# Will this change to a Trainium2 kernel pass its check?

The kernel runs 3 model parts in a row (bertb, ebf, cerebras) on the 8 cores of one Trainium2 chip. It is written with Tile and Bass and kept as a source tree under src/, which a build step joins into one file. The check builds it, runs it in the instruction-level simulator with the race detector on, and compares the outputs with a reference. The source before the change passes.

## The change

~~~diff
--- a/src/bertb/attend.py
+++ b/src/bertb/attend.py
@@ -1,6 +1,7 @@
 from src.bertb import project
-from src.bertb.config import SEG0, T
+from src.bertb.config import LOC, SEG0, T
 from src.bertb.project import windows
+from src.common import exchange
 from src.common.types import ACT, ALU, AX
 CHUNKS = (("a", 0, 256), ("a", 256, 512), ("a", 768, 512), ("b", 256, 480), ("b", 0, 256))
 N_KEY = T // 128
@@ -30,9 +31,9 @@
     nc, att = k.nc, k.s.att
     m, g = units(c)[u][1], unit0(c) + u
     nc.vector.wait_ge(att["mx"], 2 * g + 2)
-    if g >= 4:
-        nc.vector.wait_ge(att["rw"], g - 3)
-    nc.vector.tensor_reduce(k.t["nm"][0:m, g % 4 : g % 4 + 1], k.t["pm"][0:m, 2 * g % 8 : 2 * g % 8 + 2], AX.X, ALU.max, negate=True).then_inc(att["nm"], 1)
+    if g >= 8:
+        nc.vector.wait_ge(att["rw"], g - 7)
+    nc.vector.tensor_reduce(k.t["nm"][0:m, g % 8 : g % 8 + 1], k.t["pm"][0:m, 2 * g % 8 : 2 * g % 8 + 2], AX.X, ALU.max, negate=True).then_inc(att["nm"], 1)
 def turn(k, c, u):
     nc, att = k.nc, k.s.att
     m, g = units(c)[u][1], unit0(c) + u
@@ -40,7 +41,7 @@
     if u == 0 and c >= 2:
         nc.tensor.wait_ge(att["mv"], c - 1)
     row = k.arena.bank(mix_bank(c), 1, m, 128 * u, row0=64)
-    nc.tensor.matmul(row, k.t["nm"][0:m, g % 4 : g % 4 + 1], k.t["ident"][0:m, 0:m], start=True, stop=True).then_inc(att["rw"], 1)
+    nc.tensor.matmul(row, k.t["nm"][0:m, g % 8 : g % 8 + 1], k.t["ident"][0:m, 0:m], start=True, stop=True).then_inc(att["rw"], 1)
 def row_copy(k, c):
     head, q0, nq = CHUNKS[c]
     k.nc.scalar.wait_ge(k.s.att["rw"], unit0(c + 1))
@@ -101,11 +102,16 @@
             by = lambda ap: ap.rearrange("p (g r q) -> p g r q", g=3, r=8)
         op = nc.vector.tensor_tensor(out, by(num), by(t["kept"][:, half, 0:nq]), ALU.mult)
     op.then_inc(att["mv"], 1)
+HALVES = [(c, u, half) for c in range(len(CHUNKS)) for u in range(len(units(c))) for half in range(2)]
+EARLY = 8
+def step(j):
+    return (j - EARLY) * 27 // 20 if j < 28 else 2 * j - 28
 def ahead(c, i):
-    u = len(units(c))
-    if i < 8:
-        return [(score, c, j // 2, j % 2) for j in range(2 * u) if 8 * j // (2 * u) == i]
-    return [(turn, c, j) for j in range(u) if (j == u - 1) == (i == 9)]
+    out = [(score, *HALVES[j]) for j in range(EARLY, len(HALVES)) if step(j) == N_KEY * c + i]
+    if i >= 8 and c + 1 < len(CHUNKS):
+        u = len(units(c + 1))
+        out += [(turn, c + 1, j) for j in range(u) if (j == u - 1) == (i == 9)]
+    return out
 def run(k, item):
     item[0](k, *item[1:])
     if item[0] is score and item[3] == 1:
@@ -119,14 +125,15 @@
     nc.scalar.wait_ge(s.pe, n.pe)
     nc.vector.wait_ge(s.pe, n.pe)
     nc.vector.memset(k.t["mixa"][:, T:], 0.0)
-    for u in range(2):
-        run(k, (score, 0, u, 0))
-        run(k, (score, 0, u, 1))
-        project.values(k, n, u)
+    for c in range(3):
+        for half in HALVES[2 * c : 2 * c + 2]:
+            run(k, (score, *half))
+        project.values(k, n, c)
     turn(k, 0, 0)
     turn(k, 0, 1)
     row_copy(k, 0)
-    project.values(k, n, 2)
+    for half in HALVES[6:EARLY]:
+        run(k, (score, *half))
     nc.tensor.wait_ge(s.act, n.act + 3)
     n = n._replace(pe=n.pe + 3, act=n.act + 3)
     for c in range(len(CHUNKS)):
@@ -137,7 +144,7 @@
             if i == 1 and c:
                 inverse(k, n, c - 1)
                 mix(k, n, c - 1)
-            for item in ahead(c + 1, i) if c + 1 < len(CHUNKS) else ():
+            for item in ahead(c, i):
                 run(k, item)
             product(k, c, i)
             if i + 2 < N_KEY:
@@ -147,7 +154,7 @@
     inverse(k, n, c)
     mix(k, n, c)
     return n._replace(act=n.act + 2 * len(CHUNKS), dve=n.dve + 4)
-def windows_of_a(k, n):
+def send_a(k, n):
     nc, s, t = k.nc, k.s, k.t
     nc.gpsimd.wait_ge(s.att["mv"], 3)
     nc.gpsimd.wait_ge(s.pool, n.pool)
@@ -155,5 +162,13 @@
     nc.gpsimd.tensor_copy(send[:, :, 0:64], t["mixa"][:, 0:SEG0].rearrange("p (r q) -> p r q", r=8)).then_inc(s.pool, 1)
     segs = windows(t["mixa"], SEG0 - 4, 40).rearrange("p (g r) q -> p g r q", g=3)
     nc.gpsimd.tensor_copy(send[:, :, 64:].rearrange("p r (g q) -> p g r q", g=3), segs).then_inc(s.pool, 1)
+    nc.gpsimd.wait_ge(s.pool, n.pool + 2)
+    scatter(k, slice(0, 64), "mix0a")
     return n._replace(pool=n.pool + 2)
+def send_b(k):
+    k.nc.gpsimd.wait_ge(k.s.att["mv"], len(CHUNKS))
+    scatter(k, slice(64, 128), "mix0b")
+def scatter(k, rows, sem):
+    t = k.t
+    exchange.scatter(k, t["recv"][rows, :, 0:LOC], t["send"][rows].rearrange("p r q -> p (r q)"), sem, "R p (S f) -> S p R f")
 
--- a/src/bertb/config.py
+++ b/src/bertb/config.py
@@ -10,6 +10,7 @@
 SEG0 = 512
 LOC = 64 + SEGS * WIN
 TILES = ((0, 64), (64, 120))
+WIDE = 64 + 128
 HALF = LOC // 2
 EPS = 1e-5
 
--- a/src/bertb/ffn.py
+++ b/src/bertb/ffn.py
@@ -1,11 +1,16 @@
-from src.bertb.config import D, EPS, LOC, TILES
+from src.bertb.config import D, EPS, LOC, TILES, WIDE
 from src.bertb.plan import B_DOWN, B_O
 from src.common import norm, stream, transpose
 from src.common.types import ACT, ALU
 from src.common.vec import column
 ORDER = (1, 0)
+COLS = {0: slice(0, 64), 1: slice(64, WIDE)}
 def pair(k, bank, m):
     return k.arena.bank(bank, m, 1024).rearrange("p (b x) -> p b x", b=2)[:, :, 0:384]
+def pads(k, n):
+    for name in ("recv", "x1T", "hidT"):
+        k.nc.gpsimd.memset(k.t[name][:, :, LOC:], 0.0).then_inc(k.s.pool, 1)
+    return n._replace(pool=n.pool + 3)
 def halves(ap):
     return ap.rearrange("p (b x) -> p b x", b=2)
 def project(k, n):
@@ -15,20 +20,22 @@
     nc.tensor.wait_ge(s.first["rows0"], 32)
     nc.tensor.wait_ge(s.att["mx"], 2 * 16)
     for i in ORDER:
-        m = TILES[i][1]
+        m = (64, 128)[i]
         for b in range(2):
             ps = pair(k, 2 * i, m)[:, b]
-            nc.tensor.matmul(ps, t["ident"][0:m, 0:m], t["own"][0:m, i, 384 * b : 384 * b + 384], start=True, stop=False)
+            nc.tensor.matmul(ps, t["ident"][0 : TILES[i][1], 0:m], t["own"][0 : TILES[i][1], i, 384 * b : 384 * b + 384], start=True, stop=False)
             nc.tensor.matmul(ps, t["ones"][0:1, 0:m], t["rows0"][0:1, B_O + 384 * b : B_O + 384 * b + 384], start=False, stop=False)
     for w in wo:
         stream.arrived(nc.tensor, s, w)
-    nc.tensor.wait_ge(s.rx["mix0"], 16)
+    nc.tensor.wait_ge(s.rx["mix0a"], 16)
+    nc.tensor.wait_ge(s.rx["mix0b"], 16)
+    nc.tensor.wait_ge(s.pool, n.pool)
     for i in ORDER:
-        first, m = TILES[i]
+        m = (64, 128)[i]
         for r in range(8):
             for b in range(2):
                 op = nc.tensor.matmul(
-                    pair(k, 2 * i, m)[:, b], t["recv"][:, r, first : first + m], wo[r % 2].tensor[:, r // 2, 384 * b : 384 * b + 384], start=False, stop=r == 7
+                    pair(k, 2 * i, m)[:, b], t["recv"][:, r, COLS[i]], wo[r % 2].tensor[:, r // 2, 384 * b : 384 * b + 384], start=False, stop=r == 7
                 )
         op.then_inc(s.pe, 1)
     return n._replace(pe=n.pe + 2)
@@ -66,21 +73,21 @@
             nc.tensor.wait_ge(s.act, n.act + h - 3)
         ps = k.arena.bank(h % 4, 128, LOC)
         for c in range(6):
-            op = nc.tensor.matmul(ps, w.tensor[:, c, 128 * (h % 6) : 128 * (h % 6) + 128], t["x1T"][:, c, :], start=c == 0, stop=c == 5)
+            op = nc.tensor.matmul(ps, w.tensor[:, c, 128 * (h % 6) : 128 * (h % 6) + 128], t["x1T"][:, c, 0:LOC], start=c == 0, stop=c == 5)
         op.then_inc(s.pe, 1)
         nc.scalar.wait_ge(s.pe, n.pe + h + 1)
         bias = t["vec"][:, column("bertb_b_up") + h : column("bertb_b_up") + h + 1]
-        nc.scalar.activation(out=t["hidT"][:, h, :], in_=ps, func=ACT.Gelu_apprx_tanh, bias=bias).then_inc(s.act, 1)
+        nc.scalar.activation(out=t["hidT"][:, h, 0:LOC], in_=ps, func=ACT.Gelu_apprx_tanh, bias=bias).then_inc(s.act, 1)
     return n._replace(pe=n.pe + 24, act=n.act + 24)
 def down(k, n):
     nc, s, t = k.nc, k.s, k.t
     for i in ORDER:
-        first, m = TILES[i]
+        m = (64, 128)[i]
         for b in range(2):
             ps = pair(k, 4 + 2 * i, m)[:, b]
             nc.tensor.matmul(ps, t["ones"][0:1, 0:m], t["rows0"][0:1, B_DOWN + 384 * b : B_DOWN + 384 * b + 384], start=True, stop=False)
             for c in range(3):
-                x1 = t["x1T"][:, 3 * b + c, first : first + m]
+                x1 = t["x1T"][:, 3 * b + c, COLS[i]]
                 nc.tensor.matmul(ps[:, 128 * c : 128 * c + 128], x1, t["ident"][:], start=False, stop=False)
     for h in range(24):
         w = k.u[f"bertb_down{h // 6}"]
@@ -88,10 +95,10 @@
             stream.arrived(nc.tensor, s, w)
         nc.tensor.wait_ge(s.act, n.act + h + 1)
         for i in ORDER:
-            first, m = TILES[i]
+            m = (64, 128)[i]
             for b in range(2):
                 op = nc.tensor.matmul(
-                    pair(k, 4 + 2 * i, m)[:, b], t["hidT"][:, h, first : first + m], w.tensor[:, h % 6, 384 * b : 384 * b + 384], start=False, stop=h == 23
+                    pair(k, 4 + 2 * i, m)[:, b], t["hidT"][:, h, COLS[i]], w.tensor[:, h % 6, 384 * b : 384 * b + 384], start=False, stop=h == 23
                 )
             if h == 23 or (h % 6 == 5 and i == ORDER[1]):
                 op.then_inc(s.pe, 1)
@@ -100,7 +107,7 @@
     nc, s, t = k.nc, k.s, k.t
     m = TILES[i][1]
     col = lambda c: t["stat"][0:m, 16 * i + c : 16 * i + c + 1]
-    ps, tmp = pair(k, 4 + 2 * i, m), t["tmp"][0:m, i, :]
+    ps, tmp = pair(k, 4 + 2 * i, m), t[f"tmp{i}"][0:m, :]
     nc.vector.wait_ge(s.first["bcast"], 32)
     nc.vector.wait_ge(s.pe, pe)
     norm.stats(nc, s, n.dve, n.pool, ps, t["stat"], m, 16 * i, EPS, t["par"], shift=False)
--- a/src/bertb/plan.py
+++ b/src/bertb/plan.py
@@ -1,5 +1,5 @@
 from concourse import bass
-from src.bertb.config import D, HALF, LOC, T
+from src.bertb.config import D, HALF, LOC, T, WIDE
 from src.common import arena as A
 from src.common.stream import Unit, by_chunks
 from src.common.types import BF16, F32
@@ -15,8 +15,8 @@
         ("qbn", [64, PAD], BF16, 50016),
         ("qb", [128, 8 * HALF], BF16, 52608),
         ("vab", [128, 10, 2, 128], BF16, 54080),
-        ("recv", [128, 8, LOC], BF16, 59200),
-        ("rows0", [1, 2112], BF16, 62144),
+        ("recv", [128, 8, WIDE], BF16, 59200),
+        ("rows0", [1, 2112], BF16, 62272),
         ("own", [120, 2, D], BF16, 67136),
         ("gm_bm", [120, 2, D], BF16, 70208),
         ("pm", [128, 8], F32, 73280),
@@ -32,9 +32,10 @@
     ]
     ffn = [
         ("zhat", [120, 2, D], BF16, 15360),
-        ("x1T", [128, 6, LOC], BF16, 18432),
-        ("hidT", [128, 24, LOC], BF16, 20640),
-        ("tmp", [120, 2, D], F32, 29472),
+        ("x1T", [128, 6, WIDE], BF16, 18432),
+        ("hidT", [128, 24, WIDE], BF16, 20736),
+        ("tmp0", [120, D], F32, 15360),
+        ("tmp1", [120, D], F32, 29952),
     ]
     return A.table(arena, A.WORK, A.END, first + over_xs + ffn)
 PE_PROJECT, PE_VEC, PE_ATTEND, PE_OUT, PE_NORM, PE_UP, PE_DOWN, PE_END = 0, 16, 19, 22, 24, 28, 52, 57
--- a/src/cerebras/plan.py
+++ b/src/cerebras/plan.py
@@ -24,7 +24,7 @@
             ("qb_raw", [128, T], BF16, 12448),
             ("qb2", [128, 128], BF16, 12960),
             ("vc", [128, 2, T], BF16, 13216),
-            ("mask", [128, 3, T], BF16, 28320),
+            ("mask", [128, 3, T], BF16, 28448),
             ("prob2", [128, 3, T], BF16, 14240),
             ("prob2T", [128, 3, 2, 128], BF16, 15776),
             ("mix_own", [128, 384], BF16, 17312),
--- a/src/common/consts.py
+++ b/src/common/consts.py
@@ -6,7 +6,7 @@
         arena, A.CONST, A.DIAG,
         [
             ("ident", [128, 128], BF16, 0),
-            ("flip", [128, 120], BF16, 256),
+            ("flip", [128, 128], BF16, 256),
             ("ones", [128, 512], BF16, 512),
             ("vec", [128, 384], F32, 1536),
             ("vec_rows", [128, 3, 128], BF16, 3072),
@@ -26,7 +26,7 @@
     nc.gpsimd.memset(t["ident"][:], 0.0).then_inc(s.pool, 1)
     nc.gpsimd.memset(t["flip"][:], 0.0).then_inc(s.pool, 1)
     nc.gpsimd.wait_ge(s.pool, n.pool + 2)
-    for name, base, step, width in (("ident", 0, -1, 128), ("flip", -119, 1, 120)):
+    for name, base, step, width in (("ident", 0, -1, 128), ("flip", -119, 1, 128)):
         nc.gpsimd.affine_select(
             out=t[name][:], in_=t[name][:], compare_op=ALU.not_equal, fill=1.0, base=base, pattern=[[step, width]], channel_multiplier=1
         ).then_inc(s.pool, 1)
--- a/src/common/sems.py
+++ b/src/common/sems.py
@@ -13,7 +13,7 @@
     sent: object
     done: object
 ATT = ("sc", "mx", "nm", "rw", "rc", "st", "ex", "av", "mv")
-RX = ("mix0", "key0", "key1", "val0", "val1", "hand", "seg2", "mix2a", "mix2b", "row2a", "row2b", "sum2a", "sum2b", "out0", "out1", "out2a", "out2b")
+RX = ("mix0a", "mix0b", "key0", "key1", "val0", "val1", "hand", "seg2", "mix2a", "mix2b", "row2a", "row2b", "sum2a", "sum2b", "out0", "out1", "out2a", "out2b")
 FIRST = ("pid", "wk", "wq", "wv", "x0", "x1", "x2", "x3", "x4", "vec", "row", "rows0", "xpad", "own", "bcast", "pbpad", "row1", "row2", "vec2", "xs2", "ebf_bias0", "ebf_bias1")
 def alloc(tc):
     new = tc.alloc_semaphore
--- a/src/ebf/attend.py
+++ b/src/ebf/attend.py
@@ -13,7 +13,7 @@
         stream.arrived(nc.tensor, s, bias)
     if h >= 2:
         nc.tensor.wait_ge(att["ex"], ATT["ex"] + h - 1)
-    ps = k.arena.bank(2 * (h % 2), LOC, 768)
+    ps = k.arena.bank(2 * (h % 2), 128, 768)
     for g in range(3):
         window = bias.tensor[:, h % 6, 256 * g : 256 * g + 256].rearrange("p (r a i) -> p a r i", r=8, a=2)
         op = accumulate(nc, ps[:, 256 * g : 256 * g + 256], [(t["flip"][0:LOC, :], window)], start=g != 1, stop=False)
@@ -26,7 +26,7 @@
         op = accumulate(nc, ps[:, 256 * g : 256 * g + 256], [(rows_of(t["qT"], h)[:, h // 2, :], keys)], start=False, stop=g != 0)
     op.then_inc(att["sc"], 1)
     nc.vector.wait_ge(att["sc"], ATT["sc"] + h + 1)
-    nc.vector.tensor_reduce(t["max_sum"][:, h : h + 1], ps, AX.X, ALU.max, negate=True).then_inc(att["nm"], 1)
+    nc.vector.tensor_reduce(t["max_sum"][:, h : h + 1], ps[0:LOC], AX.X, ALU.max, negate=True).then_inc(att["nm"], 1)
 def exponential(k, n, h):
     nc, att, t = k.nc, k.s.att, k.t
     nc.scalar.wait_ge(att["nm"], ATT["nm"] + h + 1)
--- a/src/ebf/hand.py
+++ b/src/ebf/hand.py
@@ -4,7 +4,7 @@
 def emit(k, n):
     nc, s, t = k.nc, k.s, k.t
     m, x = 32, t["y1"][0:32, :]
-    nc.gpsimd.wait_ge(s.tx, 80)
+    nc.gpsimd.wait_ge(s.tx, 96)
     nc.gpsimd.wait_ge(s.dve, n.dve)
     nc.gpsimd.wait_ge(s.act, n.act)
     exchange.gather(k, k.dram["y1_all"][:, :], x, "seg2", "R p f -> S (R p) f")
--- a/src/ebf/merge.py
+++ b/src/ebf/merge.py
@@ -43,22 +43,23 @@
     nc.tensor.wait_ge(s.dve, n.dve)
     nc.tensor.wait_ge(s.act, n.act)
     for b in range(2):
-        ps = pair(k.arena, 4, OWN)[:, b]
+        ps = pair(k.arena, 4, 128)[:, b]
         part = slice(384 * b, 384 * b + 384)
         accumulate(nc, ps, [(t["sel"][:], t["y0"][0:LOC, 1, part])], stop=False)
-        accumulate(nc, ps, [(t["ones"][0:1, 0:OWN], t["rows1"][0:1, B_MERGE + 384 * b : B_MERGE + 384 * b + 384])], start=False, stop=False)
+        accumulate(nc, ps, [(t["ones"][0:1, 0:128], t["rows1"][0:1, B_MERGE + 384 * b : B_MERGE + 384 * b + 384])], start=False, stop=False)
     for g in range(3):
         for c in range(4 * g, 4 * g + 4):
             x = t["pairT"][:, c, :].rearrange("p (g q) -> p g q", g=3)
             op = accumulate(nc, k.arena.bank(g, 128, OWN, OWN * (c % 4)), [(t["dg3"][:, c, j, :], x[:, :, j : j + 32]) for j in range(3)])
         op.then_inc(s.pe, 1)
-        out = t["mT"][:, 4 * g : 4 * g + 4, :].rearrange("p c q -> p (c q)")
+        out = t["mT"][:, 4 * g : 4 * g + 4, 0:OWN]
         if g % 2:
             nc.scalar.wait_ge(s.pe, n.pe + g + 1)
-            nc.scalar.copy(out, k.arena.bank(g, 128, 4 * OWN)).then_inc(s.act, 1)
+            nc.scalar.copy(out, k.arena.bank(g, 128, 4 * OWN).rearrange("p (c q) -> p c q", c=4)).then_inc(s.act, 1)
         else:
             nc.vector.wait_ge(s.pe, n.pe + g + 1)
-            nc.vector.tensor_copy(out, k.arena.bank(g, 128, 4 * OWN)).then_inc(s.dve, 1)
+            nc.vector.tensor_copy(out, k.arena.bank(g, 128, 4 * OWN).rearrange("p (c q) -> p c q", c=4)).then_inc(s.dve, 1)
+    nc.tensor.wait_ge(s.pool, n.pool)
     for i in range(2):
         stream.arrived(nc.tensor, s, k.u[f"ebf_merge{i}"])
     for c in range(12):
@@ -66,7 +67,7 @@
             nc.tensor.wait_ge(s.act if c == 4 else s.dve, n.act + 1 if c == 4 else n.dve + 1 + c // 8)
         w = k.u[f"ebf_merge{c // 6}"].tensor[:, c % 6]
         for b in range(2):
-            op = accumulate(nc, pair(k.arena, 4, OWN)[:, b], [(t["mT"][:, c, :], w[:, 384 * b : 384 * b + 384])], start=False, stop=c == 11)
+            op = accumulate(nc, pair(k.arena, 4, 128)[:, b], [(t["mT"][:, c, :], w[:, 384 * b : 384 * b + 384])], start=False, stop=c == 11)
     op.then_inc(s.pe, 1)
     return n._replace(pe=n.pe + 4, dve=n.dve + 2, act=n.act + 1)
 
--- a/src/ebf/mlp.py
+++ b/src/ebf/mlp.py
@@ -35,22 +35,22 @@
         ps = k.arena.bank(h % 4, 128, OWN)
         accumulate(nc, ps, [(w.tensor[:, c, 128 * (h % 6) : 128 * (h % 6) + 128], t["h2T"][:, c, :]) for c in range(6)]).then_inc(s.pe, 1)
         nc.scalar.wait_ge(s.pe, n.pe + h + 1)
-        nc.scalar.activation(out=t["hid1T"][:, h, :], in_=ps, func=ACT.Silu, bias=bias[h]).then_inc(s.act, 1)
+        nc.scalar.activation(out=t["hid1T"][:, h, 0:OWN], in_=ps, func=ACT.Silu, bias=bias[h]).then_inc(s.act, 1)
     return n._replace(pe=n.pe + 12, act=n.act + 12)
 def down(k, n):
     nc, s, t = k.nc, k.s, k.t
     for b in range(2):
-        ps = pair(k.arena, 6, OWN)[:, b]
+        ps = pair(k.arena, 6, 128)[:, b]
         part = slice(384 * b, 384 * b + 384)
-        accumulate(nc, ps, [(t["ident"][0:OWN, 0:OWN], t["x2"][:, part])], stop=False)
-        accumulate(nc, ps, [(t["ones"][0:1, 0:OWN], t["rows1"][0:1, B_DOWN + 384 * b : B_DOWN + 384 * b + 384])], start=False, stop=False)
+        accumulate(nc, ps, [(t["ident"][0:OWN, :], t["x2"][:, part])], stop=False)
+        accumulate(nc, ps, [(t["ones"][0:1, 0:128], t["rows1"][0:1, B_DOWN + 384 * b : B_DOWN + 384 * b + 384])], start=False, stop=False)
     for h in range(12):
         w = k.u[f"ebf_down{h // 6}"]
         if h % 6 == 0:
             stream.arrived(nc.tensor, s, w)
         nc.tensor.wait_ge(s.act, n.act + h + 1)
         for b in range(2):
-            op = accumulate(nc, pair(k.arena, 6, OWN)[:, b], [(t["hid1T"][:, h, :], w.tensor[:, h % 6, 384 * b : 384 * b + 384])], start=False, stop=h == 11)
+            op = accumulate(nc, pair(k.arena, 6, 128)[:, b], [(t["hid1T"][:, h, :], w.tensor[:, h % 6, 384 * b : 384 * b + 384])], start=False, stop=h == 11)
     op.then_inc(s.pe, 1)
     n = n._replace(pe=n.pe + 12, act=n.act + 12)
     nc.vector.wait_ge(s.pe, n.pe + 1)
--- a/src/ebf/plan.py
+++ b/src/ebf/plan.py
@@ -36,7 +36,7 @@
             ("diag_g", [LOC, LOC], F32, 27840),
             ("gated", [128, 12, MID], BF16, 22112),
             ("pairT", [128, 12, MID], BF16, 24576),
-            ("mT", [128, 12, OWN], BF16, 15392),
+            ("mT", [128, 12, 128], BF16, 15392),
             ("ones_f", [128, 128], F32, 27328),
             ("prob", [128, 2, D], BF16, 29344),
             ("probT", [128, 2, 6, 128], BF16, 32416),
@@ -47,16 +47,16 @@
             ("hgT", [128, 6, LOC], BF16, 57056),
             ("key_own", [128, 6, OWN], BF16, 58496),
             ("value_own", [OWN, D], BF16, 59648),
-            ("qT", [128, 6, LOC], BF16, 61184),
+            ("qT", [128, 6, 128], BF16, 61184),
             ("x2", [OWN, D], BF16, 65792),
             ("xhat2", [OWN, D], BF16, 67328),
             ("h2T", [128, 6, OWN], BF16, 68864),
-            ("hid1T", [128, 12, OWN], BF16, 70016),
+            ("hid1T", [128, 12, 128], BF16, 18464),
             ("y1", [OWN, D], BF16, 61184),
             ("hand_all", [128, 8, 6, 32], BF16, 62720),
-            ("max_sum", [LOC, 24], F32, 27232),
-            ("sel", [LOC, OWN], BF16, 27040),
-            ("ha_own", [128, 6, OWN], BF16, 68864),
+            ("max_sum", [LOC, 24], F32, 28320),
+            ("sel", [LOC, 128], BF16, 27040),
+            ("ha_own", [128, 6, 128], BF16, 68672),
             ("xhat3", [32, D], BF16, 54080),
             ("hand_own", [128, 6, 32], BF16, 58496),
         ],
--- a/src/ebf/project.py
+++ b/src/ebf/project.py
@@ -29,12 +29,13 @@
     w = k.u["ebf_v"]
     stream.arrived(nc.tensor, s, w)
     nc.tensor.wait_ge(s.first["row1"], 48)
-    nc.vector.tensor_copy(t["ha_own"][:].rearrange("p c (g q) -> p c g q", g=3), t["haT"][:].rearrange("p c (g q) -> p c g q", g=3)[:, :, :, 4:36]).then_inc(s.dve, 1)
+    nc.vector.tensor_copy(t["ha_own"][:, :, 0:OWN].rearrange("p c (g q) -> p c g q", g=3), t["haT"][:].rearrange("p c (g q) -> p c g q", g=3)[:, :, :, 4:36]).then_inc(s.dve, 1)
     nc.tensor.wait_ge(s.dve, n.dve + 1)
+    nc.tensor.wait_ge(s.pool, n.pool)
     for b in range(2):
-        ps = pair(k.arena, 6, OWN)[:, b]
+        ps = pair(k.arena, 6, 128)[:, b]
         part = slice(384 * b, 384 * b + 384)
-        accumulate(nc, ps, [(t["ones"][0:1, 0:OWN], t["rows1"][0:1, B_V + 384 * b : B_V + 384 * b + 384])], stop=False)
+        accumulate(nc, ps, [(t["ones"][0:1, 0:128], t["rows1"][0:1, B_V + 384 * b : B_V + 384 * b + 384])], stop=False)
         accumulate(nc, ps, [(t["ha_own"][:, c, :], w.tensor[:, c, part]) for c in range(6)], start=False).then_inc(s.pe, 1)
     nc.vector.wait_ge(s.pe, n.pe + 1)
     nc.vector.tensor_copy(t["value_own"][:, 0:384], pair(k.arena, 6, OWN)[:, 0]).then_inc(s.dve, 1)
@@ -43,7 +44,7 @@
     return n._replace(pe=n.pe + 2, dve=n.dve + 2, act=n.act + 1)
 def send(k, n):
     nc, s, t = k.nc, k.s, k.t
-    nc.gpsimd.wait_ge(s.tx, 16)
+    nc.gpsimd.wait_ge(s.tx, 32)
     for i in range(2):
         nc.gpsimd.wait_ge(s.dve, n.dve - 3 + i)
         nc.gpsimd.wait_ge(s.act, n.act - 3 + 2 * i)
@@ -66,6 +67,6 @@
         ps = k.arena.bank(6 + m % 2, 128, LOC)
         accumulate(nc, ps, [(w.tensor[:, c, 128 * m : 128 * m + 128], t["haT"][:, c, :]) for c in range(6)]).then_inc(s.pe, 1)
         nc.scalar.wait_ge(s.pe, n.pe + m + 1)
-        nc.scalar.activation(out=t["qT"][:, m, :], in_=ps, func=ACT.Identity, bias=bias[m], scale=0.125).then_inc(s.act, 1)
+        nc.scalar.activation(out=t["qT"][:, m, 0:LOC], in_=ps, func=ACT.Identity, bias=bias[m], scale=0.125).then_inc(s.act, 1)
     return n._replace(pe=n.pe + 6, act=n.act + 6)
 
--- a/src/ebf/taps.py
+++ b/src/ebf/taps.py
@@ -1,6 +1,6 @@
 from src.common.types import ALU
 from src.common.vec import column
-from src.ebf.config import LOC, own
+from src.ebf.config import LOC, OWN, own
 def gate(k, n):
     k.nc.gpsimd.wait_ge(k.s.dve, n.dve)
     k.nc.gpsimd.wait_ge(k.s.pool, n.pool)
@@ -16,7 +16,15 @@
     return n._replace(pool=n.pool + 13)
 def select(k, n):
     k.nc.gpsimd.memset(k.t["ones_f"][:], 1.0).then_inc(k.s.pool, 1)
-    k.nc.gpsimd.tensor_copy(k.t["sel"][:].rearrange("p (g q) -> p g q", g=3), own(k.t["ident"][0:LOC, 0:LOC])).then_inc(k.s.pool, 1)
+    for name, first in (("sel", OWN), ("ha_own", OWN), ("qT", LOC)):
+        k.nc.gpsimd.memset(k.t[name][..., first:], 0.0).then_inc(k.s.pool, 1)
+    k.nc.gpsimd.wait_ge(k.s.pool, n.pool + 4)
+    k.nc.gpsimd.tensor_copy(k.t["sel"][:, 0:OWN].rearrange("p (g q) -> p g q", g=3), own(k.t["ident"][0:LOC, 0:LOC])).then_inc(k.s.pool, 1)
+    return n._replace(pool=n.pool + 5)
+def late_pads(k, n):
+    k.nc.gpsimd.wait_ge(k.s.dve, n.dve)
+    for name in ("mT", "hid1T"):
+        k.nc.gpsimd.memset(k.t[name][:, :, OWN:], 0.0).then_inc(k.s.pool, 1)
     return n._replace(pool=n.pool + 2)
 def diagonals(k, out, first, taps):
     t, shape = k.t, [128, taps, 128]
--- a/src/schedule.py
+++ b/src/schedule.py
@@ -55,10 +55,9 @@
     n = vec.transpose(nc, s, n, k.arena, t["vec_rows"], t["ident"], t["vec"], 0)
     n = taps.gate(k, n)
     n = attend.emit(k, n)
-    n = attend.windows_of_a(k, n)
-    nc.gpsimd.wait_ge(s.att["mv"], len(attend.CHUNKS))
-    nc.gpsimd.wait_ge(s.pool, n.pool)
-    exchange.scatter(k, t["recv"][:], t["send"][:].rearrange("p r q -> p (r q)"), "mix0", "R p (S f) -> S p R f")
+    n = attend.send_a(k, n)
+    attend.send_b(k)
+    n = ffn.pads(k, n)
     n = taps.merge(k, n)
     n = ffn.project(k, n)
     nc.sync.wait_ge(s.pe, n.pe)
@@ -79,6 +78,7 @@
     output.send(k, n)
     n = gate.up(k, n)
     n = gate.scale(k, n)
+    n = taps.late_pads(k, n)
     n = ebf_project.queries(k, n)
     n = ebf_attend.emit(k, n)
     k.nc.sync.wait_ge(k.s.dve, n.dve)
@@ -110,7 +110,7 @@
         cer_output.send(k, n, i)
     for i in range(2):
         exchange.collect(k, "out2" + "ab"[i], 1)
-    exchange.leave(k, 13, output.SENDS + ebf_output.SENDS + 2)
+    exchange.leave(k, 14, output.SENDS + ebf_output.SENDS + 2)
 def store(tc, outs, dram, t):
     nc = tc.nc
     with tc.If(nc.partition_id() == 0):
~~~

## Review

The change widens tiles, splits the mix scatter in two and reorders the score units. Where does src/bertb/plan.py place the tiles whose sizes or offsets the change alters, and which neighbours lie beside them?

~~~text
$ cat -n src/bertb/plan.py | sed -n '1,57p'
1	from concourse import bass
2	from src.bertb.config import D, HALF, LOC, T
3	from src.common import arena as A
4	from src.common.stream import Unit, by_chunks
5	from src.common.types import BF16, F32
6	PAD = T + 8
7	def tensors(arena):
8	    first = [
9	        ("xs", [128, 10, D], BF16, 0),
10	        ("xT", [128, 6, PAD], BF16, 15360),
11	        ("wkqv", [128, 3, 6, 192], BF16, 30816),
12	        ("ka", [128, T], BF16, 42336),
13	        ("kb", [128, T], BF16, 44896),
14	        ("qa", [128, T], BF16, 47456),
15	        ("qbn", [64, PAD], BF16, 50016),
16	        ("qb", [128, 8 * HALF], BF16, 52608),
17	        ("vab", [128, 10, 2, 128], BF16, 54080),
18	        ("recv", [128, 8, LOC], BF16, 59200),
19	        ("rows0", [1, 2112], BF16, 62144),
20	        ("own", [120, 2, D], BF16, 67136),
21	        ("gm_bm", [120, 2, D], BF16, 70208),
22	        ("pm", [128, 8], F32, 73280),
23	        ("nm", [128, 16], BF16, 73312),
24	        ("y0", [120, 2, D], BF16, 73568),
25	    ]
26	    over_xs = [
27	        ("pt", [128, 4, 512], BF16, 0),
28	        ("mixa", [64, PAD], BF16, 4096),
29	        ("send", [128, 8, LOC], BF16, 6688),
30	        ("rinv", [64, 512], F32, 9632),
31	        ("kept", [64, 2, 480], F32, 11680),
32	    ]
33	    ffn = [
34	        ("zhat", [120, 2, D], BF16, 15360),
35	        ("x1T", [128, 6, LOC], BF16, 18432),
36	        ("hidT", [128, 24, LOC], BF16, 20640),
37	        ("tmp", [120, 2, D], F32, 29472),
38	    ]
39	    return A.table(arena, A.WORK, A.END, first + over_xs + ffn)
40	PE_PROJECT, PE_VEC, PE_ATTEND, PE_OUT, PE_NORM, PE_UP, PE_DOWN, PE_END = 0, 16, 19, 22, 24, 28, 52, 57
41	ATT = {"sc": 32, "mx": 32, "nm": 16, "rw": 16, "rc": 5, "st": 50, "ex": 50, "av": 50, "mv": 5}
42	B_KQV, B_O, B_DOWN = 0, 576, 1344
43	def units(ins):
44	    wo, up, down = ins["bertb_w_o"], ins["bertb_w_up"], ins["bertb_w_down"]
45	    lo, hi = slice(0, 64), slice(64, 128)
46	    out = []
47	    for h in range(2):
48	        a = bass.AP(wo, 128 * h * D, [[D, 64], [192 * D, 4], [1, D]])
49	        b = bass.AP(wo, 64 * D, [[D, 64], [192 * D, 4], [1, D]])
50	        out.append(Unit(f"bertb_wo{h}", [128, 4, D], [(lo, a), (hi, b)], PE_NORM))
51	    for b in range(4):
52	        src = up[:, 768 * b : 768 * b + 768].rearrange("(k p) n -> p k n", p=128)
53	        out.append(Unit(f"bertb_up{b}", [128, 6, 768], by_chunks(src, 3), PE_UP + 6 * b + 6))
54	    for b in range(4):
55	        src = down[768 * b : 768 * b + 768, :].rearrange("(k p) n -> p k n", p=128)
56	        out.append(Unit(f"bertb_down{b}", [128, 6, D], by_chunks(src, 3), PE_DOWN + b + 1 + b // 3))
57	    return out
~~~

In what order are the phases emitted in src/schedule.py, and where do the sends stand?

~~~text
$ cat -n src/schedule.py | sed -n '1,80p'
1	from contextlib import ExitStack
2	from src.bertb import attend, ffn, load, output, project
3	from src.bertb import plan as bertb_plan
4	from src.cerebras import attend as cer_attend
5	from src.cerebras import load as cer_load
6	from src.cerebras import mlp as cer_mlp
7	from src.cerebras import out as cer_out
8	from src.cerebras import output as cer_output
9	from src.cerebras import plan as cer_plan
10	from src.cerebras import project as cer_project
11	from src.common import arena as A
12	from src.common import consts, exchange, sems, stream, vec
13	from src.common.kernel import Kernel
14	from src.common.types import BF16, Counts
15	from src.ebf import attend as ebf_attend
16	from src.ebf import gate, hand, merge, mlp, norm_in, taps
17	from src.ebf import load as ebf_load
18	from src.ebf import output as ebf_output
19	from src.ebf import plan as ebf_plan
20	from src.ebf import project as ebf_project
21	def run(tc, ins, outs):
22	    nc = tc.nc
23	    with ExitStack() as stack:
24	        arena = A.Arena(nc, stack)
25	        t = consts.tensors(arena) | bertb_plan.tensors(arena) | ebf_plan.tensors(arena) | cer_plan.tensors(arena)
26	        shapes = {"y0": [1280, 768], "y1": [768, 768], "y1_all": [256, 768], "xpad": [264, 768], "pbpad": [12, ebf_plan.PB]}
27	        dram = {name: nc.dram_tensor(f"{name}_rows", shape, BF16) for name, shape in shapes.items()}
28	        pid = nc.sync.partition_id()
29	        units = stream.place(arena, bertb_plan.units(ins) + ebf_plan.units(ins, dram["pbpad"], pid) + cer_plan.units(ins, pid))
30	        k = Kernel(nc, sems.alloc(tc), t, units, arena, ins, dram)
31	        done = {(k.s.done, 1): [dram["y0"][:]], (k.s.done, 2): [dram["y1"][:]], (k.s.done, 3): [t["y2_all0"][:]]}
32	        rest = [x[:] for name, x in t.items() if name != "y2_all0"] + [u.tensor[:] for u in units.values()]
33	        done[k.s.done, 4] = rest + [arena.psum[:]] + [dram[x][:] for x in ("y1_all", "xpad", "pbpad")]
34	        with tc.tile_critical(name="stack", done=done):
35	            n = bertb(k, pid)
36	            n = ebf(k, n, pid)
37	            cerebras(k, n, pid)
38	        store(tc, outs, dram, t)
39	def bertb(k, pid):
40	    nc, s, t = k.nc, k.s, k.t
41	    n = Counts()
42	    consts.load_id(nc, s, t)
43	    load.first_act(k)
44	    load.first_sync(k)
45	    n = consts.emit(nc, s, n, t)
46	    load.rows_sync(k)
47	    load.own_sync(k, pid)
48	    vec.load(nc, s, k.ins, t["vec_rows"])
49	    cer_load.columns(k, pid)
50	    ebf_load.position_bias(k)
51	    stream.load(nc, s, [u for u in k.u.values() if u.after <= bertb_plan.PE_OUT])
52	    n = project.frames(k, n)
53	    n = project.emit(k, n)
54	    n = project.half_of_b(k, n)
55	    n = vec.transpose(nc, s, n, k.arena, t["vec_rows"], t["ident"], t["vec"], 0)
56	    n = taps.gate(k, n)
57	    n = attend.emit(k, n)
58	    n = attend.windows_of_a(k, n)
59	    nc.gpsimd.wait_ge(s.att["mv"], len(attend.CHUNKS))
60	    nc.gpsimd.wait_ge(s.pool, n.pool)
61	    exchange.scatter(k, t["recv"][:], t["send"][:].rearrange("p r q -> p (r q)"), "mix0", "R p (S f) -> S p R f")
62	    n = taps.merge(k, n)
63	    n = ffn.project(k, n)
64	    nc.sync.wait_ge(s.pe, n.pe)
65	    ebf_load.rows(k)
66	    stream.load(nc, s, [u for u in k.u.values() if bertb_plan.PE_OUT < u.after <= ebf_plan.PE_ATTEND])
67	    n = ffn.norm_a(k, n)
68	    before_up = n
69	    ffn.up(k, n)
70	    n = ffn.down(k, before_up)
71	    n = ffn.norm_m(k, n, 1, bertb_plan.PE_END - 1)
72	    return taps.select(k, n)
73	def ebf(k, n, pid):
74	    n = norm_in.emit(k, n)
75	    n = ebf_project.keys(k, n)
76	    n = ebf_project.values(k, n)
77	    ebf_project.send(k, n)
78	    n = ffn.norm_m(k, n, 0, bertb_plan.PE_END)
79	    output.send(k, n)
80	    n = gate.up(k, n)
~~~

In src/ebf/plan.py the change widens mT, qT, hid1T, sel and ha_own. At which offsets do those tiles and their neighbours lie before the change?

~~~text
$ cat -n src/ebf/plan.py | sed -n '1,80p'
1	from concourse import bass
2	from src.bertb import plan as before
3	from src.common import arena as A
4	from src.common.stream import Unit, by_chunks
5	from src.common.types import BF16, F32
6	from src.ebf.config import D, LOC, MID, OWN
7	PE_NORM = before.PE_END
8	PE_KEYS = PE_NORM + 2
9	PE_VALUES = PE_KEYS + 6
10	PE_GATE = PE_VALUES + 2
11	PE_QUERIES = PE_GATE + 27
12	PE_ATTEND = PE_QUERIES + 6
13	PE_PROJECT = PE_ATTEND + 7
14	PE_MERGE = PE_PROJECT + 8
15	PE_NORM_M = PE_MERGE + 4
16	PE_UP = PE_NORM_M + 2
17	PE_DOWN = PE_UP + 12
18	PE_HAND = PE_DOWN + 1
19	PE_END = PE_HAND + 1
20	B_V, B_MERGE, B_DOWN = 0, 768, 1536
21	PB = 1552
22	def tensors(arena):
23	    diagonals = A.table(arena, A.DIAG, A.WORK, [("dg7", [128, 12, 7, 128], BF16, 0), ("dg3", [128, 12, 3, 128], BF16, 21504)])
24	    return diagonals | A.table(
25	        arena, A.WORK, A.END,
26	        [
27	            ("rows1", [1, 2304], BF16, 0),
28	            ("mixn", [128, D], BF16, 4608),
29	            ("mixT1", [128, 6, LOC], BF16, 6144),
30	            ("aT", [128, 12, LOC], BF16, 9632),
31	            ("uT", [128, 12, LOC], BF16, 12512),
32	            ("cT", [128, 12, LOC], BF16, 15392),
33	            ("sq", [128, 12, LOC], BF16, 18272),
34	            ("mean_g", [128, LOC], F32, 21152),
35	            ("var_g", [LOC, 2], F32, 21632),
36	            ("diag_g", [LOC, LOC], F32, 27840),
37	            ("gated", [128, 12, MID], BF16, 22112),
38	            ("pairT", [128, 12, MID], BF16, 24576),
39	            ("mT", [128, 12, OWN], BF16, 15392),
40	            ("ones_f", [128, 128], F32, 27328),
41	            ("prob", [128, 2, D], BF16, 29344),
42	            ("probT", [128, 2, 6, 128], BF16, 32416),
43	            ("key_all", [128, 8, 6, OWN], BF16, 35648),
44	            ("value_all", [128, 6, D], BF16, 44864),
45	            ("xhat", [LOC, D], BF16, 54080),
46	            ("haT", [128, 6, LOC], BF16, 55616),
47	            ("hgT", [128, 6, LOC], BF16, 57056),
48	            ("key_own", [128, 6, OWN], BF16, 58496),
49	            ("value_own", [OWN, D], BF16, 59648),
50	            ("qT", [128, 6, LOC], BF16, 61184),
51	            ("x2", [OWN, D], BF16, 65792),
52	            ("xhat2", [OWN, D], BF16, 67328),
53	            ("h2T", [128, 6, OWN], BF16, 68864),
54	            ("hid1T", [128, 12, OWN], BF16, 70016),
55	            ("y1", [OWN, D], BF16, 61184),
56	            ("hand_all", [128, 8, 6, 32], BF16, 62720),
57	            ("max_sum", [LOC, 24], F32, 27232),
58	            ("sel", [LOC, OWN], BF16, 27040),
59	            ("ha_own", [128, 6, OWN], BF16, 68864),
60	            ("xhat3", [32, D], BF16, 54080),
61	            ("hand_own", [128, 6, 32], BF16, 58496),
62	        ],
63	    )
64	def units(ins, pbpad, pid):
65	    w = lambda name, c0, c1: ins[f"ebf_w_{name}"][:, c0:c1].rearrange("(k p) n -> p k n", p=128)
66	    rows = lambda name, r0, r1: ins[f"ebf_w_{name}"][r0:r1, :].rearrange("(k p) n -> p k n", p=128)
67	    out = [
68	        Unit("ebf_k", [128, 6, D], by_chunks(w("k", 0, D), 3), PE_VALUES),
69	        Unit("ebf_v", [128, 6, D], by_chunks(w("v", 0, D), 3), PE_GATE),
70	    ]
71	    for b, done in ((2, 6), (3, 12), (0, 19), (1, 26)):
72	        out.append(Unit(f"ebf_in{b}", [128, 6, D], by_chunks(w("in", D * b, D * b + D), 3), PE_GATE + done))
73	    out.append(Unit("ebf_q", [128, 6, D], by_chunks(w("q", 0, D), 3), PE_ATTEND))
74	    for b in range(2):
75	        window = lambda q: bass.AP(pbpad, pid * -32 + (736 - 256 * (2 - q) + 6 * b * PB), [[1, 40], [PB, 6], [1, D]])
76	        parts = [(slice(40 * q, 40 * q + 40), window(q)) for q in range(3)]
77	        out.append(Unit(f"ebf_bias{b}", [LOC, 6, D], parts[0:2], PE_ATTEND + 2 + 4 * b, parts[2]))
78	    for b in range(2):
79	        out.append(Unit(f"ebf_out{b}", [128, 6, D], by_chunks(rows("out", D * b, D * b + D), 3), PE_PROJECT))
80	    out.append(Unit("ebf_o", [128, 6, D], by_chunks(w("o", 0, D), 3), PE_MERGE))
~~~

The plans showed tmp0 now at 15360, the offset of zhat, uT ending past 15360, and mT and hid1T lying over cT, sq and mean_g. Which phases follow in src/schedule.py, and where would late_pads fall?

~~~text
$ cat -n src/schedule.py | sed -n '73,120p'
73	def ebf(k, n, pid):
74	    n = norm_in.emit(k, n)
75	    n = ebf_project.keys(k, n)
76	    n = ebf_project.values(k, n)
77	    ebf_project.send(k, n)
78	    n = ffn.norm_m(k, n, 0, bertb_plan.PE_END)
79	    output.send(k, n)
80	    n = gate.up(k, n)
81	    n = gate.scale(k, n)
82	    n = ebf_project.queries(k, n)
83	    n = ebf_attend.emit(k, n)
84	    k.nc.sync.wait_ge(k.s.dve, n.dve)
85	    cer_load.rows(k, pid)
86	    stream.load(k.nc, k.s, [u for u in k.u.values() if u.after > ebf_plan.PE_ATTEND])
87	    n = merge.project(k, n)
88	    n = merge.emit(k, n)
89	    n = mlp.norm_m(k, n)
90	    before_up = n
91	    mlp.up(k, n)
92	    n = mlp.down(k, before_up)
93	    n = hand.emit(k, n)
94	    ebf_output.send(k, n)
95	    exchange.collect(k, "out0", output.SENDS)
96	    return n
97	def cerebras(k, n, pid):
98	    n = cer_load.masks(k, n)
99	    cer_load.residual(k, pid)
100	    n = cer_project.gains(k, n)
101	    n = cer_project.emit(k, n)
102	    n = cer_attend.emit(k, n)
103	    n = cer_out.emit(k, n)
104	    n = cer_mlp.norm_m(k, n)
105	    exchange.collect(k, "out1", ebf_output.SENDS)
106	    n = cer_mlp.up(k, n)
107	    n = cer_mlp.down(k, n)
108	    for i in range(2):
109	        n = cer_mlp.total(k, n, i)
110	        cer_output.send(k, n, i)
111	    for i in range(2):
112	        exchange.collect(k, "out2" + "ab"[i], 1)
113	    exchange.leave(k, 13, output.SENDS + ebf_output.SENDS + 2)
114	def store(tc, outs, dram, t):
115	    nc = tc.nc
116	    with tc.If(nc.partition_id() == 0):
117	        for i in range(2):
118	            nc.sync.dma_start(out=outs[i][:, :], in_=dram[f"y{i}"][:, :])
119	        for i in range(2):
120	            nc.sync.dma_start(out=outs[2][128 * i : 128 * i + 128, :], in_=t[f"y2_all{i}"][:])
~~~

The schedule showed late_pads would stand between gate.scale and the queries, and norm_m for rows 0 after the ebf send. In src/bertb/ffn.py, what do the lines show of the pe increments in down and of the waits in norm_m before tmp is written?

~~~text
$ cat -n src/bertb/ffn.py | sed -n '85,112p'
85	    for h in range(24):
86	        w = k.u[f"bertb_down{h // 6}"]
87	        if h % 6 == 0:
88	            stream.arrived(nc.tensor, s, w)
89	        nc.tensor.wait_ge(s.act, n.act + h + 1)
90	        for i in ORDER:
91	            first, m = TILES[i]
92	            for b in range(2):
93	                op = nc.tensor.matmul(
94	                    pair(k, 4 + 2 * i, m)[:, b], t["hidT"][:, h, first : first + m], w.tensor[:, h % 6, 384 * b : 384 * b + 384], start=False, stop=h == 23
95	                )
96	            if h == 23 or (h % 6 == 5 and i == ORDER[1]):
97	                op.then_inc(s.pe, 1)
98	    return n._replace(pe=n.pe + 29, act=n.act + 24)
99	def norm_m(k, n, i, pe):
100	    nc, s, t = k.nc, k.s, k.t
101	    m = TILES[i][1]
102	    col = lambda c: t["stat"][0:m, 16 * i + c : 16 * i + c + 1]
103	    ps, tmp = pair(k, 4 + 2 * i, m), t["tmp"][0:m, i, :]
104	    nc.vector.wait_ge(s.first["bcast"], 32)
105	    nc.vector.wait_ge(s.pe, pe)
106	    norm.stats(nc, s, n.dve, n.pool, ps, t["stat"], m, 16 * i, EPS, t["par"], shift=False)
107	    nc.vector.wait_ge(s.dve, n.dve + 3)
108	    nc.vector.scalar_tensor_tensor(halves(tmp), ps, col(norm.MEAN), halves(t["gm_bm"][0:m, 0, :]), ALU.subtract, ALU.mult).then_inc(s.dve, 1)
109	    nc.vector.wait_ge(s.dve, n.dve + 4)
110	    nc.vector.wait_ge(s.pool, n.pool + 2)
111	    nc.vector.scalar_tensor_tensor(t["y0"][0:m, i, :], tmp, col(norm.RSTD), t["gm_bm"][0:m, 1, :], ALU.mult, ALU.add).then_inc(s.dve, 1)
112	    return n._replace(dve=n.dve + 5, pool=n.pool + 2)
~~~

The change reorders the score and turn steps, and of src/bertb/attend.py nothing beyond the lines in the diff has been printed. What do score, turn, row_copy and product wait for and raise, and which PSUM banks do they take?

~~~text
$ cat -n src/bertb/attend.py | sed -n '1,80p'
1	from src.bertb import project
2	from src.bertb.config import SEG0, T
3	from src.bertb.project import windows
4	from src.common.types import ACT, ALU, AX
5	CHUNKS = (("a", 0, 256), ("a", 256, 512), ("a", 768, 512), ("b", 256, 480), ("b", 0, 256))
6	N_KEY = T // 128
7	N_UNIT = sum(-(-q // 128) for _, _, q in CHUNKS)
8	RING = 4
9	def units(c):
10	    _, q0, nq = CHUNKS[c]
11	    return [(q0 + u, min(128, nq - u)) for u in range(0, nq, 128)]
12	def unit0(c):
13	    return sum(len(units(i)) for i in range(c))
14	def mix_bank(c):
15	    return 7 - c % 2
16	def score(k, c, u, half):
17	    nc, att = k.nc, k.s.att
18	    head, (q, m) = CHUNKS[c][0], units(c)[u]
19	    j = 2 * (unit0(c) + u) + half
20	    banks = k.arena.bank(2 * (j % 2), m, 1024).rearrange("p (b x) -> p b x", b=2)
21	    if j >= 2:
22	        nc.tensor.wait_ge(att["mx"], j - 1)
23	    for b in range(2):
24	        key = 640 * half + 320 * b
25	        op = nc.tensor.matmul(banks[:, b, 0:320], k.t[f"q{head}"][:, q : q + m], k.t[f"k{head}"][:, key : key + 320], start=True, stop=True)
26	    op.then_inc(att["sc"], 1)
27	    nc.vector.wait_ge(att["sc"], j + 1)
28	    nc.vector.tensor_reduce(k.t["pm"][0:m, j % 8 : j % 8 + 1], banks[:, :, 0:320], AX.XY, ALU.max).then_inc(att["mx"], 1)
29	def negate(k, c, u):
30	    nc, att = k.nc, k.s.att
31	    m, g = units(c)[u][1], unit0(c) + u
32	    nc.vector.wait_ge(att["mx"], 2 * g + 2)
33	    if g >= 4:
34	        nc.vector.wait_ge(att["rw"], g - 3)
35	    nc.vector.tensor_reduce(k.t["nm"][0:m, g % 4 : g % 4 + 1], k.t["pm"][0:m, 2 * g % 8 : 2 * g % 8 + 2], AX.X, ALU.max, negate=True).then_inc(att["nm"], 1)
36	def turn(k, c, u):
37	    nc, att = k.nc, k.s.att
38	    m, g = units(c)[u][1], unit0(c) + u
39	    nc.tensor.wait_ge(att["nm"], g + 1)
40	    if u == 0 and c >= 2:
41	        nc.tensor.wait_ge(att["mv"], c - 1)
42	    row = k.arena.bank(mix_bank(c), 1, m, 128 * u, row0=64)
43	    nc.tensor.matmul(row, k.t["nm"][0:m, g % 4 : g % 4 + 1], k.t["ident"][0:m, 0:m], start=True, stop=True).then_inc(att["rw"], 1)
44	def row_copy(k, c):
45	    head, q0, nq = CHUNKS[c]
46	    k.nc.scalar.wait_ge(k.s.att["rw"], unit0(c + 1))
47	    k.nc.scalar.copy(k.t[f"q{head}"][64:65, q0 : q0 + nq], k.arena.bank(mix_bank(c), 1, nq, row0=64)).then_inc(k.s.att["rc"], 1)
48	def turned(k, c, i):
49	    nc, att = k.nc, k.s.att
50	    head, q0, nq = CHUNKS[c]
51	    e = N_KEY * c + i
52	    if i == 0:
53	        nc.tensor.wait_ge(att["rc"], c + 1)
54	    if e >= 2:
55	        nc.tensor.wait_ge(att["ex"], e - 1)
56	    nc.tensor.matmul(
57	        k.arena.bank(4 + e % 2, 128, nq), k.t[f"k{head}"][:, 128 * i : 128 * i + 128], k.t[f"q{head}"][:, q0 : q0 + nq], start=True, stop=True
58	    ).then_inc(att["st"], 1)
59	def exponential(k, c, i):
60	    nc, att = k.nc, k.s.att
61	    nq, e = CHUNKS[c][2], N_KEY * c + i
62	    nc.scalar.wait_ge(att["st"], e + 1)
63	    if e >= RING:
64	        nc.scalar.wait_ge(att["av"], e - RING + 1)
65	    nc.scalar.activation(out=k.t["pt"][:, e % RING, 0:nq], in_=k.arena.bank(4 + e % 2, 128, nq), func=ACT.Exp).then_inc(att["ex"], 1)
66	def product(k, c, i):
67	    nc, att = k.nc, k.s.att
68	    head, _, nq = CHUNKS[c]
69	    e = N_KEY * c + i
70	    nc.tensor.wait_ge(att["ex"], e + 1)
71	    nc.tensor.matmul(
72	        k.arena.bank(mix_bank(c), 128, nq), k.t["vab"][:, i, "ab".index(head), :], k.t["pt"][:, e % RING, 0:nq], start=i == 0, stop=i == N_KEY - 1
73	    ).then_inc(att["av"], 1)
74	def inverse(k, n, c):
75	    nc, s, att, t = k.nc, k.s, k.s.att, k.t
76	    nq = CHUNKS[c][2]
77	    nc.scalar.wait_ge(att["av"], N_KEY * (c + 1))
78	    if c:
79	        nc.scalar.wait_ge(att["mv"], c)
80	    nc.scalar.activation(out=t["rinv"][:, 0:nq], in_=k.arena.bank(mix_bank(c), 64, nq, row0=64), func=ACT.Ln).then_inc(s.act, 1)
~~~

The same file continues to line 158 with mix, which the change leaves as it is, and with ahead and emit, which it rewrites. In what order does the loop emit the scores, turns, products and the mix, and which counts follow?

~~~text
$ cat -n src/bertb/attend.py | sed -n '81,158p'
81	    nc.scalar.wait_ge(s.act, n.act + 2 * c + 1)
82	    nc.scalar.activation(out=t["rinv"][:, 0:nq], in_=t["rinv"][:, 0:nq], func=ACT.Exp, scale=-1.0).then_inc(s.act, 1)
83	def mix(k, n, c):
84	    nc, s, att, t = k.nc, k.s, k.s.att, k.t
85	    head, q0, nq = CHUNKS[c]
86	    num, rinv = k.arena.bank(mix_bank(c), 64, nq), t["rinv"][:, 0:nq]
87	    nc.vector.wait_ge(s.act, n.act + 2 * c + 2)
88	    if head == "a":
89	        nc.vector.tensor_tensor(t["mixa"][:, q0 : q0 + nq], num, rinv, ALU.mult).then_inc(att["mv"], 1)
90	        return
91	    dve = n.dve + 2 * (c - 3)
92	    for half in range(2):
93	        nc.vector.tensor_scalar(t["kept"][:, half, 0:nq], rinv, t["par"][0:64, 1 - half : 2 - half], None, ALU.mult).then_inc(s.dve, 1)
94	    for half in range(2):
95	        nc.vector.wait_ge(s.dve, dve + 1 + half)
96	        out = t["send"][64:128]
97	        if q0 == 0:
98	            out, by = out[:, :, 32 * half : 32 * half + 32], lambda ap: ap.rearrange("p (r q) -> p r q", r=8)
99	        else:
100	            out = out[:, :, 64:].rearrange("p r (g q) -> p g r q", g=3)[:, :, :, 20 * half : 20 * half + 20]
101	            by = lambda ap: ap.rearrange("p (g r q) -> p g r q", g=3, r=8)
102	        op = nc.vector.tensor_tensor(out, by(num), by(t["kept"][:, half, 0:nq]), ALU.mult)
103	    op.then_inc(att["mv"], 1)
104	def ahead(c, i):
105	    u = len(units(c))
106	    if i < 8:
107	        return [(score, c, j // 2, j % 2) for j in range(2 * u) if 8 * j // (2 * u) == i]
108	    return [(turn, c, j) for j in range(u) if (j == u - 1) == (i == 9)]
109	def run(k, item):
110	    item[0](k, *item[1:])
111	    if item[0] is score and item[3] == 1:
112	        negate(k, *item[1:3])
113	def emit(k, n):
114	    nc, s = k.nc, k.s
115	    nc.tensor.wait_ge(s.act, n.act)
116	    nc.tensor.wait_ge(s.dve, n.dve)
117	    nc.tensor.wait_ge(s.pool, 12)
118	    nc.scalar.preload_act_table_set("natural_log_exp_and_others")
119	    nc.scalar.wait_ge(s.pe, n.pe)
120	    nc.vector.wait_ge(s.pe, n.pe)
121	    nc.vector.memset(k.t["mixa"][:, T:], 0.0)
122	    for u in range(2):
123	        run(k, (score, 0, u, 0))
124	        run(k, (score, 0, u, 1))
125	        project.values(k, n, u)
126	    turn(k, 0, 0)
127	    turn(k, 0, 1)
128	    row_copy(k, 0)
129	    project.values(k, n, 2)
130	    nc.tensor.wait_ge(s.act, n.act + 3)
131	    n = n._replace(pe=n.pe + 3, act=n.act + 3)
132	    for c in range(len(CHUNKS)):
133	        turned(k, c, 0)
134	        turned(k, c, 1)
135	        for i in range(N_KEY):
136	            exponential(k, c, i)
137	            if i == 1 and c:
138	                inverse(k, n, c - 1)
139	                mix(k, n, c - 1)
140	            for item in ahead(c + 1, i) if c + 1 < len(CHUNKS) else ():
141	                run(k, item)
142	            product(k, c, i)
143	            if i + 2 < N_KEY:
144	                turned(k, c, i + 2)
145	        if c + 1 < len(CHUNKS):
146	            row_copy(k, c + 1)
147	    inverse(k, n, c)
148	    mix(k, n, c)
149	    return n._replace(act=n.act + 2 * len(CHUNKS), dve=n.dve + 4)
150	def windows_of_a(k, n):
151	    nc, s, t = k.nc, k.s, k.t
152	    nc.gpsimd.wait_ge(s.att["mv"], 3)
153	    nc.gpsimd.wait_ge(s.pool, n.pool)
154	    send = t["send"][0:64]
155	    nc.gpsimd.tensor_copy(send[:, :, 0:64], t["mixa"][:, 0:SEG0].rearrange("p (r q) -> p r q", r=8)).then_inc(s.pool, 1)
156	    segs = windows(t["mixa"], SEG0 - 4, 40).rearrange("p (g r) q -> p g r q", g=3)
157	    nc.gpsimd.tensor_copy(send[:, :, 64:].rearrange("p r (g q) -> p g r q", g=3), segs).then_inc(s.pool, 1)
158	    return n._replace(pool=n.pool + 2)
~~~

The lines showed the att waits in score, negate and turn; the change moves negate's wait on rw from g - 3 to g - 7 and leaves the others; rings of 8 in nm fit sixteen columns. tmp0 now lies under uT and cT while norm_m for rows 0 runs. In src/ebf/gate.py, who writes uT, cT and sq, and behind which waits?

~~~text
$ cat -n src/ebf/gate.py | sed -n '1,73p'
1	from src.common import stream
2	from src.common.mm import accumulate, cols
3	from src.common.types import ACT, ALU
4	from src.common.vec import column
5	from src.ebf.config import CH, EPS, LOC
6	ORDER = tuple(range(12, 24)) + tuple(range(12))
7	SUM_AT, VAR_AT = 13, 20
8	def up(k, n):
9	    nc, s, t = k.nc, k.s, k.t
10	    bias = cols(t["vec"], column("ebf_b_in"), 24)
11	    for i, h in enumerate(ORDER):
12	        if i == SUM_AT:
13	            sum_channels(k, n)
14	            center(k, n)
15	        if i == VAR_AT:
16	            variance(k, n)
17	        w = k.u[f"ebf_in{h // 6}"]
18	        if h % 6 == 0:
19	            stream.arrived(nc.tensor, s, w)
20	        if i >= 4:
21	            nc.tensor.wait_ge(s.act, n.act + i - 3)
22	        else:
23	            nc.tensor.wait_ge(s.dve, n.dve)
24	            nc.tensor.wait_ge(s.act, n.act)
25	        ps = k.arena.bank(i % 4, 128, LOC)
26	        accumulate(nc, ps, [(w.tensor[:, c, 128 * (h % 6) : 128 * (h % 6) + 128], t["hgT"][:, c, :]) for c in range(6)]).then_inc(s.pe, 1)
27	        nc.scalar.wait_ge(s.pe, n.pe + i + 1 + (i >= SUM_AT) + (i >= VAR_AT))
28	        dst = t["uT"][:, h - 12, :] if h >= 12 else t["aT"][:, h, :]
29	        nc.scalar.activation(out=dst, in_=ps, func=ACT.Gelu_apprx_tanh, bias=bias[h]).then_inc(s.act, 1)
30	    nc.tensor.wait_ge(s.dve, n.dve + 5)
31	    accumulate(nc, k.arena.bank(4, 128, LOC), [(t["ones_f"][0:LOC, :], t["diag_g"][:])]).then_inc(s.pe, 1)
32	    return n._replace(pe=n.pe + 27, act=n.act + 24, dve=n.dve + 5, pool=n.pool + 1)
33	def sum_channels(k, n):
34	    k.nc.tensor.wait_ge(k.s.act, n.act + 12)
35	    ones = k.t["ones"][:, 0:128]
36	    accumulate(k.nc, k.arena.bank(4, 128, LOC), [(ones, k.t["uT"][:, c, :]) for c in range(12)]).then_inc(k.s.pe, 1)
37	def everywhere(stat):
38	    return stat.unsqueeze(1).broadcast_to([128, 12, LOC])
39	def center(k, n):
40	    nc, s, t = k.nc, k.s, k.t
41	    nc.vector.wait_ge(s.pe, n.pe + SUM_AT + 1)
42	    nc.vector.tensor_scalar(t["mean_g"][:], k.arena.bank(4, 128, LOC), 1.0 / CH, None, ALU.mult).then_inc(s.dve, 1)
43	    nc.vector.wait_ge(s.dve, n.dve + 1)
44	    nc.vector.tensor_tensor(t["cT"][:], t["uT"][:], everywhere(t["mean_g"][:]), ALU.subtract).then_inc(s.dve, 1)
45	    nc.vector.wait_ge(s.dve, n.dve + 2)
46	    nc.vector.tensor_tensor(t["sq"][:], t["cT"][:], t["cT"][:], ALU.mult).then_inc(s.dve, 1)
47	def variance(k, n):
48	    nc, s, t = k.nc, k.s, k.t
49	    nc.tensor.wait_ge(s.dve, n.dve + 3)
50	    var = k.arena.bank(5, LOC, 1)
51	    accumulate(nc, var, [(t["sq"][:, c, :], t["ones"][:, 0:1]) for c in range(12)]).then_inc(s.pe, 1)
52	    nc.vector.wait_ge(s.pe, n.pe + VAR_AT + 2)
53	    nc.vector.tensor_scalar(t["var_g"][:, 0:1], var, 1.0 / CH, EPS, ALU.mult, ALU.add).then_inc(s.dve, 1)
54	    nc.gpsimd.wait_ge(s.dve, n.dve + 4)
55	    nc.gpsimd.tensor_tensor(t["var_g"][:, 1:2], t["var_g"][:, 0:1], t["par"][0:LOC, 4:5], ALU.pow).then_inc(s.pool, 1)
56	    nc.vector.wait_ge(s.pool, n.pool + 1)
57	    nc.vector.tensor_scalar(t["diag_g"][:], t["ident"][0:LOC, 0:LOC], t["var_g"][:, 1:2], None, ALU.mult).then_inc(s.dve, 1)
58	def scale(k, n):
59	    nc, s, t = k.nc, k.s, k.t
60	    nc.vector.wait_ge(s.pe, n.pe)
61	    nc.vector.tensor_tensor(t["cT"][:], t["cT"][:], everywhere(k.arena.bank(4, 128, LOC)), ALU.mult).then_inc(s.dve, 1)
62	    gain, bias = cols(t["vec"], column("ebf_g_s"), 12), cols(t["vec"], column("ebf_b_s"), 12)
63	    nc.vector.wait_ge(s.dve, n.dve + 1)
64	    nc.scalar.wait_ge(s.dve, n.dve + 1)
65	    for c in range(7):
66	        nc.vector.tensor_scalar(t["uT"][:, c, :], t["cT"][:, c, :], gain[c], bias[c], ALU.mult, ALU.add).then_inc(s.dve, 1)
67	    for c in range(7, 12):
68	        nc.scalar.activation(out=t["uT"][:, c, :], in_=t["cT"][:, c, :], func=ACT.Identity, bias=bias[c], scale=gain[c]).then_inc(s.act, 1)
69	    nc.vector.wait_ge(s.dve, n.dve + 8)
70	    nc.vector.wait_ge(s.act, n.act + 5)
71	    for side, edge in ((2, slice(0, 4)), (3, slice(LOC - 4, LOC))):
72	        nc.vector.tensor_scalar(t["uT"][:, :, edge], t["uT"][:, :, edge], t["par"][:, side : side + 1], None, ALU.mult).then_inc(s.dve, 1)
73	    return n._replace(dve=n.dve + 10, act=n.act + 5)
~~~

Gate up makes PE wait for n.dve, which includes norm_m for rows 0, so tmp0 is read before uT is written; scale's last DVE steps wait for Activation. In src/ebf/merge.py, which tiles and banks are touched before mT is filled, and what orders them after late_pads?

~~~text
$ cat -n src/ebf/merge.py | sed -n '1,71p'
1	from src.common import stream
2	from src.common.mm import accumulate, cols, pair
3	from src.common.types import ACT, ALU
4	from src.common.vec import column
5	from src.ebf.config import LOC, MID, OWN, near
6	from src.ebf.plan import B_MERGE
7	def project(k, n):
8	    nc, s, t = k.nc, k.s, k.t
9	    w = k.u["ebf_o"]
10	    bias = cols(t["vec"], column("ebf_b_o"), 6)
11	    nc.tensor.wait_ge(s.dve, n.dve - 3)
12	    for c in range(6):
13	        op = nc.tensor.transpose(k.arena.bank16(c // 3, 128, LOC, LOC * (c % 3)), t["mixn"][0:LOC, 128 * c : 128 * c + 128], t["ident"][0:LOC, 0:LOC])
14	        if c % 3 == 2:
15	            op.then_inc(s.pe, 1)
16	    flat = lambda b: t["mixT1"][:, 3 * b : 3 * b + 3, :].rearrange("p c q -> p (c q)")
17	    nc.vector.wait_ge(s.pe, n.pe + 1)
18	    nc.vector.tensor_copy(flat(0), k.arena.bank16(0, 128, 3 * LOC)).then_inc(s.dve, 1)
19	    nc.scalar.wait_ge(s.pe, n.pe + 2)
20	    nc.scalar.copy(flat(1), k.arena.bank16(1, 128, 3 * LOC)).then_inc(s.act, 1)
21	    stream.arrived(nc.tensor, s, w)
22	    nc.tensor.wait_ge(s.dve, n.dve + 1)
23	    nc.tensor.wait_ge(s.act, n.act + 1)
24	    for m in range(6):
25	        if m >= 4:
26	            nc.tensor.wait_ge(s.act if m % 2 else s.dve, (n.act if m % 2 else n.dve) + m // 2)
27	        ps = k.arena.bank(2 + m % 4, 128, MID)
28	        accumulate(nc, ps, [(w.tensor[:, c, 128 * m : 128 * m + 128], near(t["mixT1"][:, c, :])) for c in range(6)]).then_inc(s.pe, 1)
29	        dst = t["pairT"][:, m, :]
30	        if m % 2:
31	            nc.scalar.wait_ge(s.pe, n.pe + 2 + m + 1)
32	            nc.scalar.activation(out=dst, in_=ps, func=ACT.Identity, bias=bias[m]).then_inc(s.act, 1)
33	        else:
34	            nc.vector.wait_ge(s.pe, n.pe + 2 + m + 1)
35	            nc.vector.tensor_scalar(dst, ps, bias[m], None, ALU.add).then_inc(s.dve, 1)
36	    nc.vector.wait_ge(s.dve, n.dve + 4)
37	    nc.vector.wait_ge(s.act, n.act + 4)
38	    for side, edge in ((2, slice(0, 1)), (3, slice(MID - 1, MID))):
39	        nc.vector.tensor_scalar(t["pairT"][:, :, edge], t["pairT"][:, :, edge], t["par"][:, side : side + 1], None, ALU.mult).then_inc(s.dve, 1)
40	    return n._replace(pe=n.pe + 8, dve=n.dve + 6, act=n.act + 4)
41	def emit(k, n):
42	    nc, s, t = k.nc, k.s, k.t
43	    nc.tensor.wait_ge(s.dve, n.dve)
44	    nc.tensor.wait_ge(s.act, n.act)
45	    for b in range(2):
46	        ps = pair(k.arena, 4, OWN)[:, b]
47	        part = slice(384 * b, 384 * b + 384)
48	        accumulate(nc, ps, [(t["sel"][:], t["y0"][0:LOC, 1, part])], stop=False)
49	        accumulate(nc, ps, [(t["ones"][0:1, 0:OWN], t["rows1"][0:1, B_MERGE + 384 * b : B_MERGE + 384 * b + 384])], start=False, stop=False)
50	    for g in range(3):
51	        for c in range(4 * g, 4 * g + 4):
52	            x = t["pairT"][:, c, :].rearrange("p (g q) -> p g q", g=3)
53	            op = accumulate(nc, k.arena.bank(g, 128, OWN, OWN * (c % 4)), [(t["dg3"][:, c, j, :], x[:, :, j : j + 32]) for j in range(3)])
54	        op.then_inc(s.pe, 1)
55	        out = t["mT"][:, 4 * g : 4 * g + 4, :].rearrange("p c q -> p (c q)")
56	        if g % 2:
57	            nc.scalar.wait_ge(s.pe, n.pe + g + 1)
58	            nc.scalar.copy(out, k.arena.bank(g, 128, 4 * OWN)).then_inc(s.act, 1)
59	        else:
60	            nc.vector.wait_ge(s.pe, n.pe + g + 1)
61	            nc.vector.tensor_copy(out, k.arena.bank(g, 128, 4 * OWN)).then_inc(s.dve, 1)
62	    for i in range(2):
63	        stream.arrived(nc.tensor, s, k.u[f"ebf_merge{i}"])
64	    for c in range(12):
65	        if c % 4 == 0:
66	            nc.tensor.wait_ge(s.act if c == 4 else s.dve, n.act + 1 if c == 4 else n.dve + 1 + c // 8)
67	        w = k.u[f"ebf_merge{c // 6}"].tensor[:, c % 6]
68	        for b in range(2):
69	            op = accumulate(nc, pair(k.arena, 4, OWN)[:, b], [(t["mT"][:, c, :], w[:, 384 * b : 384 * b + 384])], start=False, stop=c == 11)
70	    op.then_inc(s.pe, 1)
71	    return n._replace(pe=n.pe + 4, dve=n.dve + 2, act=n.act + 1)
~~~

The merge lines show PE waiting for n.pool in the change. Which lines in src/ use the semaphores tx and rx mix0, so that the counts 32, 96 and 14 can be checked against the sends?

~~~text
$ grep -rnE 's\.tx|mix0|exchange\.(scatter|gather|leave)|local_sem|"tx"|tx=|tx:' src
src/ebf/hand.py:7:    nc.gpsimd.wait_ge(s.tx, 80)
src/ebf/hand.py:10:    exchange.gather(k, k.dram["y1_all"][:, :], x, "seg2", "R p f -> S (R p) f")
src/ebf/hand.py:23:    exchange.gather(k, t["hand_all"][:].rearrange("p r c q -> p r (c q)"), t["hand_own"][:].rearrange("p c q -> p (c q)"), "hand", "R p f -> S p R f")
src/ebf/project.py:46:    nc.gpsimd.wait_ge(s.tx, 16)
src/ebf/project.py:52:        exchange.gather(k, to, mine, f"key{i}", "R p f -> S p R f")
src/ebf/project.py:57:        exchange.gather(k, t["value_all"][:, :, part], t["value_own"][:, part], f"val{i}", "R (g i) f -> S (R i) g f", g=6)
src/schedule.py:61:    exchange.scatter(k, t["recv"][:], t["send"][:].rearrange("p r q -> p (r q)"), "mix0", "R p (S f) -> S p R f")
src/schedule.py:113:    exchange.leave(k, 13, output.SENDS + ebf_output.SENDS + 2)
src/common/exchange.py:5:    k.nc.gpsimd.remote_dma_broadcast_einops(out, in_, remote_sem=k.s.rx[sem], local_sem=k.s.tx, rearrange=pattern)
src/common/exchange.py:7:    k.nc.gpsimd.remote_dma_broadcast_einops(out, in_, remote_sem=k.s.rx[sem], local_sem=k.s.tx, repeat=pattern, sizes=sizes or None)
src/common/exchange.py:16:                out_ap=out, in_ap=in_, remote_sem=k.s.rx[sem], local_sem=k.s.sent, pid=to.pnc, routing_id=to.rid, dma_engine_mask=mask
src/common/exchange.py:27:    k.nc.gpsimd.wait_ge(k.s.tx, ARRIVED * broadcasts)
src/common/sems.py:12:    tx: object
src/common/sems.py:16:RX = ("mix0", "key0", "key1", "val0", "val1", "hand", "seg2", "mix2a", "mix2b", "row2a", "row2b", "sum2a", "sum2b", "out0", "out1", "out2a", "out2b")
src/common/sems.py:29:        tx=new("tx"),
src/cerebras/mlp.py:72:        exchange.scatter(k, t["sum_all"][:, :, i, :], t["part"][:, i, :], "sum2" + "ab"[i], "R p (S c) -> S p R c")
src/cerebras/attend.py:38:        exchange.gather(k, t["mix_all"][:, :, part], t["mix_own"][:, part], sem, "R p f -> S p R f")
src/cerebras/out.py:24:        exchange.gather(k, t["row_all"][:, :, i, :].bitcast(F32), t["row_own"][:, i, :].bitcast(F32), "row2" + "ab"[i], "R p f -> S p R f")
src/bertb/ffn.py:25:    nc.tensor.wait_ge(s.rx["mix0"], 16)
~~~

Counts 32, 96 and 14 match the listed sends. select clears pads over hidT and rows0 without a wait of its own, so its order hangs on Pool's earlier steps. In src/common/norm.py, on which engine and behind which wait do the stats raise the pool count?

~~~text
$ cat -n src/common/norm.py | sed -n '1,23p'
1	from src.common.types import ACT, ALU
2	MEAN, VAR, RSTD, SHIFT = 12, 13, 14, 15
3	REGION = 16
4	def stats(nc, s, dve, pool, x, stat, m, base, eps, par, shift=True):
5	    st = stat[0:m, base : base + 12].rearrange("p (a b) -> p a b", a=2)
6	    for i in range(2):
7	        nc.vector.bn_stats(out=st[:, i, :], in_=x[:, i, :]).then_inc(s.dve, 1)
8	    nc.vector.wait_ge(s.dve, dve + 2)
9	    nc.vector.bn_aggr(out=stat[0:m, base + MEAN : base + VAR + 1], in_=st).then_inc(s.dve, 1)
10	    rstd(nc, s, dve + 3, pool, stat, m, base, eps, par)
11	    if shift:
12	        col = lambda c: stat[0:m, base + c : base + c + 1]
13	        nc.gpsimd.wait_ge(s.pool, pool + 2)
14	        nc.gpsimd.tensor_scalar(col(SHIFT), col(MEAN), col(RSTD), -1.0, ALU.mult, ALU.mult).then_inc(s.pool, 1)
15	def rstd(nc, s, dve, pool, stat, m, base, eps, par):
16	    col = lambda c: stat[0:m, base + c : base + c + 1]
17	    nc.gpsimd.wait_ge(s.dve, dve)
18	    nc.gpsimd.tensor_scalar(col(VAR), col(VAR), eps, None, ALU.add).then_inc(s.pool, 1)
19	    nc.gpsimd.wait_ge(s.pool, pool + 1)
20	    nc.gpsimd.tensor_tensor(col(RSTD), col(VAR), par[0:m, 4:5], ALU.pow).then_inc(s.pool, 1)
21	def normalize(nc, s, out, x, stat, m, base):
22	    col = lambda c: stat[0:m, base + c : base + c + 1]
23	    nc.scalar.activation(out=out, in_=x, func=ACT.Identity, bias=col(SHIFT), scale=col(RSTD)).then_inc(s.act, 1)
~~~

norm.py showed Pool waiting for DVE, which waited for PE, so select follows down's last product for rows 1. The read lines gave these placement hazards an order; still open are the Ellipsis index in select, the half-partition encoding for 64 rows and the semaphore budget. Does the check accept the kernel?

## Verdict

1. The change pads operands to 128 columns, moves tiles, deepens nm to eight, spreads scores and splits mix0.
2. Bertb placement: recv ends at 59200+3072=62272, x1T at 18432+2304=20736, hidT at 20736+9216=29952, each where its neighbour starts.
3. tmp0 shares zhat's bytes and meets uT and cT. gate.up lines 23-24 make PE wait for n.dve, which includes norm_m, before uT is written.
4. mT and hid1T end at 18464 and 21536, over cT, sq and mean_g. late_pads waits for scale's DVE count, and gate lines 69-70 put Activation's reads before it. merge waits for n.pool.
5. select writes over rows0, own and hidT; norm.py line 17 puts Pool after DVE, which waited for PE. values waits for n.pool.
6. Negate g waits for turn g-8. Chunks 1 to 4 finish scoring at steps 4, 14, 25 and 34, before turns at 8, 18, 28 and 38, so no cycle appears.
7. tx: two broadcasts give 32, six give 96, fourteen stand at leave. Each rx name but the four out names has one broadcast.
8. Open: Ellipsis indexing, half-partition encoding and semaphore budget. These likely hold; the weightiest, tmp0, is closed.

Forecast: passes.

## The check

~~~text
tile_stack_bertb_ebf_cerebras.py: 41 modules, 1904 lines
Relative error of output 0 in the simulator: 3.541e-03
Relative error of output 1 in the simulator: 5.658e-03
Relative error of output 2 in the simulator: 6.308e-03
1 passed
~~~

## What the pass rests on

The check accepted the kernel: one passed, with relative errors of 3.541e-03, 5.658e-03 and 6.308e-03 on the three outputs. The pads of recv are cleared by Pool after send_b, and PE reads them as columns 184 to 192. Does anything besides the pool wait in ffn.project order those two accesses?

The wait of PE for n.pool in project of src/bertb/ffn.py orders Pool's memset of the last columns of recv before the matmuls that now read 128 columns of it. The arrivals mix0a and mix0b order the remote writes and the earlier send, while the memset stands on Pool after send_b, so they likely do not cover it. Without the wait, the memset and the first wide matmul on recv should be unordered, and the race detector should stop the run on the bytes of recv.

~~~diff
--- a/src/bertb/ffn.py
+++ b/src/bertb/ffn.py
@@ -29,7 +29,6 @@
         stream.arrived(nc.tensor, s, w)
     nc.tensor.wait_ge(s.rx["mix0a"], 16)
     nc.tensor.wait_ge(s.rx["mix0b"], 16)
-    nc.tensor.wait_ge(s.pool, n.pool)
     for i in ORDER:
         m = (64, 128)[i]
         for r in range(8):
~~~

A data race: the race detector likely raises RaceCondition between the Pool memset of recv in pads and a PE matmul in project of src/bertb/ffn.py, before outputs are compared.

~~~text
tile_stack_bertb_ebf_cerebras.py: 41 modules, 1903 lines
E   concourse.bass_interp.WorkerRaceCondition: Worker process crashed during simulation: 1 (exit code 1), 2 (exit code 1), 3 (exit code 1), 5 (exit code 1), 6 (exit code 1), 7 (exit code 1), 8 (exit code 1)
E   Worker 1 raised bass_rust.RaceCondition: Single-core race (core 0)
E   READ(timed_kernel/recv_113) without proper synchronization with prior op WRITE(timed_kernel/recv_113) which is Pool instruction #33, but this READ is only synchronized with Pool instructions through #32.
E   Prior Instruction I-1292 :  PL Memset out=[dt.bfloat16@timed_kernel/recv_113_set+184:[[1536, 128], [192, 8], [1, 8]]] mode=Const constant=0  update:S[pool]++1 layer=timed_kernel
E   Current Instruction I-1324 :  PE Matmult wait:S[rx_mix0b]>=16 out=[dt.float32@psum_set+1024:[[4096, 128], [1, 384]]] in=[dt.bfloat16@timed_kernel/bertb_wo0_193_set:[[3072, 128], [1, 384]], dt.bfloat16@timed_kernel/recv_113_set+64:[[1536, 128], [1, 128]]] start_tensor_calc=False stop_tensor_calc=False tile_size=(128, 128) tile_position=(0, 0)  layer=timed_kernel
E   Prior WRITE AP: PhysicalAccessPattern(ap=[[1536, 128], [192, 8], [1, 8]], offset=184, dtype=dt.bfloat16, dynamic_ap_info=None, memref='timed_kernel/recv_113', memsetref='timed_kernel/recv_113_set', shape_register=None, bass_ap=None)
E   Current READ AP: PhysicalAccessPattern(ap=[[1536, 128], [1, 128]], offset=64, dtype=dt.bfloat16, dynamic_ap_info=None, memref='timed_kernel/recv_113', memsetref='timed_kernel/recv_113_set', shape_register=None, bass_ap=None)
E   Shadow view of prior WRITE:585
E   Shadow view of current READ:629
E   Prior Instruction Traceback:
E     File "test_sim_stack_bertb_ebf_cerebras.py", line 1161, in test_tile_stack_bertb_ebf_cerebras
E       _rtest()
E     File "test_sim_stack_bertb_ebf_cerebras.py", line 867, in test_tile_stack_bertb_ebf_cerebras
E       _ret = tile_stack_bertb_ebf_cerebras_kernel(tc, ins, outs)
E     File "src/main.py:15, in tile_stack_bertb_ebf_cerebras_kernel
E       schedule__run(tc, ins, outs)
E     File "src/schedule.py:35, in schedule__run
E       n = schedule__bertb(k, pid)
E     File "src/schedule.py:60, in schedule__bertb
E       n = bertb_ffn__pads(k, n)
E     File "src/bertb/ffn.py:12, in bertb_ffn__pads
E       k.nc.gpsimd.memset(k.t[name][:, :, bertb_config__LOC:], 0.0).then_inc(k.s.pool, 1)
E   Current Instruction Traceback:
E     File "test_sim_stack_bertb_ebf_cerebras.py", line 1161, in test_tile_stack_bertb_ebf_cerebras
E       _rtest()
E     File "test_sim_stack_bertb_ebf_cerebras.py", line 867, in test_tile_stack_bertb_ebf_cerebras
E       _ret = tile_stack_bertb_ebf_cerebras_kernel(tc, ins, outs)
E     File "src/main.py:15, in tile_stack_bertb_ebf_cerebras_kernel
E       schedule__run(tc, ins, outs)
E     File "src/schedule.py:35, in schedule__run
E       n = schedule__bertb(k, pid)
E     File "src/schedule.py:62, in schedule__bertb
E       n = bertb_ffn__project(k, n)
E     File "src/bertb/ffn.py:36, in bertb_ffn__project
E       op = nc.tensor.matmul(
E   caused by RuntimeError: in instruction I-1324: OpDebugInfo(OpDebugInfoData { op_name: None, tensorizer_id: None, filename: Some("tile_stack_bertb_ebf_cerebras.py"), lineno: Some(649), bass_funcname: Some("bertb_ffn__project"), kernel_name: Some("test_tile_stack_bertb_ebf_cerebras:timed_kernel"), 
E   (The other workers' errors are in this exception's `raised`, and on stderr.)
1 failed
~~~

## Why

In src/bertb/ffn.py the widened tile of project reads columns 64 to 192 of recv. The scatters mix0a and mix0b fill columns up to 184; Pool's memset in pads clears the last eight. PE waits for both arrivals and for s.pool to reach n.pool. With the pool wait removed and both arrival waits kept, worker 1 raised RaceCondition between that memset and a PE matmul reading recv; with it, the check passed. The runs do not isolate the other parts, such as tmp0 over uT and cT, where gate.up makes PE wait for n.dve, or the pads of mT and hid1T.

In these versions, PE's reads of recv held where a PE wait covered each writer of the bytes read, and failed where the arrivals were awaited but Pool's memset was not.

Read before the verdict: src/bertb/plan.py:1-57, src/schedule.py:1-80, src/ebf/plan.py:1-80, src/schedule.py:73-120, src/bertb/ffn.py:85-112, src/bertb/attend.py:1-80, src/bertb/attend.py:81-158, src/ebf/gate.py:1-73, src/ebf/merge.py:1-71, src/common/norm.py:1-23.
